# Will this change to a Trainium2 kernel pass its check?

The kernel runs 3 model parts in a row (swinl, fnetl, tinyllama) on the 8 cores of one Trainium2 chip. It is written with Tile and Bass and kept as a source tree under src/, which a build step joins into one file. The check builds it, runs it in the instruction-level simulator with the race detector on, and compares the outputs with a reference. The source before the change passes.

## The change

~~~diff
--- a/src/fnetl/norm.py
+++ b/src/fnetl/norm.py
@@ -18,19 +18,15 @@
     nc, vec, cg, x1 = net.nc, net.vec, net["f_c_a"], net.tile("f_x1")
     nc.gpsimd.tensor_tensor(x1[:], cg[:], widen(vec.cols(net, "fnetl_b_a0"), c.OWN), ALU.add)
     nc.gpsimd.tensor_tensor(x1[:], x1[:], widen(vec.cols(net, "fnetl_b_m0down"), c.OWN), ALU.add)
-def sum_on_pe(net, n):
+def add_up(net, n):
     got, z, (lo, hi) = net[f"f_got_{n}"], net.tile(f"f_z2_{n}"), c.PARTS[n]
     bank = net.banks.f32(c.KD, hi - lo)
     net.first["norm_" + n] = accumulate(net.nc, bank[:], [(net["ident"][:], got[:, r]) for r in range(8)])
     net.nc.vector.tensor_tensor(z[:], bank[:], net["f_x1"][:, :, lo:hi], ALU.add)
-def sum_on_dve(net, n):
-    got, z, (lo, hi) = net[f"f_got_{n}"], net.tile(f"f_z2_{n}"), c.PARTS[n]
-    for r in range(8):
-        net.nc.vector.tensor_tensor(z[:], got[:, r], z[:] if r else net["f_x1"][:, :, lo:hi], ALU.add)
-def norm_b(net, n, total):
+def norm_b(net, n):
     nc, z, yT, t = net.nc, net.tile(f"f_z2_{n}"), net.tile(f"f_yT_{n}"), c.PARTS[n][1] - c.PARTS[n][0]
     vec, work, rstd = net.vec, scratch(net, n), []
-    total(net, n)
+    add_up(net, n)
     yield from center_steps(net, z[:], work, vec.cols(net, "fnetl_g_b0"), c.EPS, rstd)
     nc.vector.tensor_tensor(work[1], work[1], spread(rstd[0][:], c.KD), ALU.mult)
     nc.vector.tensor_tensor(yT[:], work[1], widen(vec.cols(net, "fnetl_b_b0"), t), ALU.add)
--- a/src/fnetl/run.py
+++ b/src/fnetl/run.py
@@ -29,15 +29,15 @@
     send_part(net, "c")
     rest = Filler(chain(f_mlp.up_steps(net, "r"), f_mlp.down_steps(net, "r")))
     rest.run(24)
-    norm = f_norm.norm_b(net, "c", f_norm.sum_on_pe)
+    norm = f_norm.norm_b(net, "c")
     rest.run(next(norm))
     stream.issue("down_1", t_load.load_down(net, t_config.BLOCKS[2:]), gate=net.first["norm_c"])
     drive(chain(norm, t_mlp.norm(net)), rest)
     count = ex.gather("tn", flat(net["t_xn"]), net["t_send"][:].rearrange("p k t -> p (k t)"))
-    ex.wait("tn", count, net["t_xn"][:], block=True)
+    ex.wait("tn", count, net["t_xn"][:])
     rest.rest()
     preload(net, ACT.Silu)
-    send_part(net, "r")
+    send_part(net, "r", block=True)
     send_rows(net)
 def send_part(net, n, block=False):
     ex = net.ex
@@ -49,7 +49,7 @@
     count = ex.gather_rows("tx", net["f_rows_c"][: 8 * f_config.CRIT, :], mine)
     ex.wait("tx", count, net["f_rows_c"][:])
     yield 0
-    yield from f_norm.norm_b(net, "r", f_norm.sum_on_dve)
+    yield from f_norm.norm_b(net, "r")
     yield 0
     f_norm.turn_out(net, "r", net["f_rows_r"][: f_config.REST, 0, :])
     f_norm.send_rows(net)
~~~

## Review

The diff moves block=True from the wait on tn to send_part for part r, and makes norm_b for part r accumulate in PSUM instead of on the vector engine. What does src/fnetl/run.py show about the order of these steps and the other users of block?

~~~text
$ cat -n src/fnetl/run.py | sed -n '1,70p'
1	from itertools import chain
2	from src.common.base import ACT
3	from src.common.filler import Filler, Warm, drive, warm
4	from src.common.tables import preload
5	from src.common.views import flat
6	from src.fnetl import config as f_config, mix as f_mix, mlp as f_mlp, norm as f_norm
7	from src.swinl.run import send_rows
8	from src.tinyllama import config as t_config, load as t_load, mlp as t_mlp
9	def fnet(net, stream):
10	    ex, y = net.ex, net["s_y"]
11	    count = ex.turn("x", net["f_x"][:], y[:])
12	    ex.wait("x", count, net["f_x"][:])
13	    warm(net, 14)
14	    f_mix.mix_tokens(net)
15	    count = ex.turn("pq", net["f_pq_in"][:], net["f_pq"][:])
16	    ex.wait("pq", count, net["f_pq_in"][:])
17	    warm(net, 10)
18	    z = f_mix.mix_features(net)
19	    stream.issue("down_0", t_load.load_down(net, t_config.BLOCKS[:2]), gate=net.first["features"])
20	    drive(f_norm.norm_a(net, z), Warm(net))
21	    for n in "cr":
22	        every, h = net[f"f_h_all_{n}"], net[f"f_h_{n}"]
23	        count = ex.gather("h" + n, flat(every), h[:].rearrange("p k t -> p (k t)"))
24	        ex.wait("h" + n, count, every[:], block=n == "c")
25	    f_norm.residual(net)
26	    warm(net, 8)
27	    for steps in (f_mlp.up_steps(net, "c"), f_mlp.down_steps(net, "c")):
28	        Filler(steps).rest()
29	    send_part(net, "c")
30	    rest = Filler(chain(f_mlp.up_steps(net, "r"), f_mlp.down_steps(net, "r")))
31	    rest.run(24)
32	    norm = f_norm.norm_b(net, "c", f_norm.sum_on_pe)
33	    rest.run(next(norm))
34	    stream.issue("down_1", t_load.load_down(net, t_config.BLOCKS[2:]), gate=net.first["norm_c"])
35	    drive(chain(norm, t_mlp.norm(net)), rest)
36	    count = ex.gather("tn", flat(net["t_xn"]), net["t_send"][:].rearrange("p k t -> p (k t)"))
37	    ex.wait("tn", count, net["t_xn"][:], block=True)
38	    rest.rest()
39	    preload(net, ACT.Silu)
40	    send_part(net, "r")
41	    send_rows(net)
42	def send_part(net, n, block=False):
43	    ex = net.ex
44	    count = ex.turn("f" + n, flat(net[f"f_got_{n}"]), flat(net[f"f_part_{n}"]))
45	    ex.wait("f" + n, count, net[f"f_got_{n}"][:], block=block)
46	def hand_over(net):
47	    ex, mine = net.ex, net.tile("f_mine_c")[: f_config.CRIT, :]
48	    f_norm.turn_out(net, "c", mine)
49	    count = ex.gather_rows("tx", net["f_rows_c"][: 8 * f_config.CRIT, :], mine)
50	    ex.wait("tx", count, net["f_rows_c"][:])
51	    yield 0
52	    yield from f_norm.norm_b(net, "r", f_norm.sum_on_dve)
53	    yield 0
54	    f_norm.turn_out(net, "r", net["f_rows_r"][: f_config.REST, 0, :])
55	    f_norm.send_rows(net)
~~~

Lines 36-41 of src/fnetl/run.py put rest.rest() and part r after the wait on tn, and hand_over at 46 runs norm_b for r inside another interleaving. The lines did not show what block does nor the driver. Following ex.wait, ex.turn and banks.f32 from the diff and the listing: where are these, block and hand_over defined and used over src/?

~~~text
$ grep -rnE 'block\b|def (wait|turn|gather|gather_rows|f32|accumulate|drive)\b|hand_over|banks\.|Banks\(|Exchange\(' src
src/swinl/proj.py:9:    bank = net.banks.f32(c.HALF)
src/swinl/proj.py:40:        bank = net.banks.bf16(2, P)
src/swinl/mlp.py:18:    bank = net.banks.f32(c.HALF)
src/swinl/run.py:34:    net.banks.use(range(2))
src/swinl/run.py:54:    net.banks.use(ALL_BANKS)
src/swinl/attend.py:22:    two = net.banks.two(4, 2 * P)
src/swinl/attend.py:29:def turn(net, t, g):
src/swinl/attend.py:31:    bank = net.banks.bf16(n, P)
src/swinl/attend.py:36:    bank = net.banks.f32(c.HEADS, c.HD + 1)
src/swinl/attend.py:45:    bank = net.banks.bf16(c.KC, P)
src/swinl/qkv.py:24:        bank = net.banks.bf16(2, P)
src/swinl/qkv.py:30:    bank = net.banks.f32(2, P)
src/swinl/qkv.py:35:    bank = net.banks.f32(2, P)
src/swinl/qkv.py:43:    bank = net.banks.f32(c.C)
src/schedule.py:36:        net.ex = ex = Exchange(net, EXCHANGES, [net.tile(n) for n in received])
src/common/filler.py:7:        bank = net.banks.f32(COLS)
src/common/filler.py:25:def drive(chain, filler):
src/common/colnorm.py:10:    bank = net.banks.f32(t)
src/common/colnorm.py:16:    bank = net.banks.f32(1)
src/common/colnorm.py:23:    out = net.banks.f32(t)
src/common/banks.py:19:    def f32(self, *shape):
src/common/vectors.py:26:    def turn(self, net):
src/common/vectors.py:31:            bank = net.banks.bf16(P)
src/common/turns.py:2:    for i, block in enumerate(blocks):
src/common/turns.py:3:        rows, cols = block.shape
src/common/turns.py:4:        nc.tensor.transpose(bank[:cols, i, :rows], block, ident[:rows, :rows])
src/common/weights.py:5:        self.major, self.rest, self.block = major, rest, slice(first, first + cols)
src/common/weights.py:13:        full = net.ins[self.source][0 : self.tiles * P, self.block]
src/common/weights.py:18:            return tile, tile[0 : self.rest, 0, :], net.ins[self.source][self.tiles * P :, self.block]
src/common/matmul.py:1:def accumulate(nc, out, pairs, start=True, stop=True):
src/common/exchange.py:14:    def gather(self, name, every, mine):
src/common/exchange.py:16:    def gather_rows(self, name, every, mine):
src/common/exchange.py:18:    def turn(self, name, got, sent):
src/common/exchange.py:20:    def wait(self, name, count, *buffers, block=False):
src/common/exchange.py:21:        return self.cc.wait_inc(self.sem(name), count, acquire=list(buffers), block_collective=block)
src/common/exchange.py:36:    def swap(self, name, dst, src, block=False):
src/common/exchange.py:38:        return self.wait(name, 16, dst, block=block)
src/common/net.py:7:        self.banks = Banks(tc)
src/common/net.py:21:        self.banks.close()
src/common/pipeline.py:7:        ring = [self.net.banks.f32(*shape) for _ in range(banks)]
(60 lines in all)
~~~

The list was cut at 40 of 60 lines and did not show where hand_over is used; it gave src/common/exchange.py:18-21 for turn and wait, where block becomes block_collective, and banks.py:19 for f32. How does exchange.py choose the semaphore and the count for each named exchange?

~~~text
$ cat -n src/common/exchange.py | sed -n '1,50p'
1	from concourse.replica_groups import get_cc_xor_peer_info
2	from src.common.base import CORES, ENG, GROUPS
3	class Exchange:
4	    def __init__(self, net, names, buffers):
5	        self.net, self.slot = net, {n: i for i, n in enumerate(names)}
6	        self.held = net.tc.collective(replica_groups=GROUPS, sems=len(names), shared_outs=[b[:] for b in buffers])
7	        self.cc = self.held.__enter__()
8	        self.gains = {}
9	        self.from_others = 3 * 16 + 4 * 8
10	    def close(self):
11	        self.held.__exit__(None, None, None)
12	    def sem(self, name):
13	        return self.cc.sems[self.slot[name]]
14	    def gather(self, name, every, mine):
15	        return self.cc.remote_dma_broadcast_einops(every, mine, remote_sem=self.sem(name), repeat="R p f -> S p R f")
16	    def gather_rows(self, name, every, mine):
17	        return self.cc.remote_dma_broadcast_einops(every, mine, remote_sem=self.sem(name), repeat="R p f -> S (R p) f")
18	    def turn(self, name, got, sent):
19	        return self.cc.remote_dma_broadcast_einops(got, sent, remote_sem=self.sem(name), rearrange="R P S F -> S P R F")
20	    def wait(self, name, count, *buffers, block=False):
21	        return self.cc.wait_inc(self.sem(name), count, acquire=list(buffers), block_collective=block)
22	    def send_pieces(self, name, pieces_of, to):
23	        gains = {}
24	        for arm in self.net.tc.SwitchCoreId([ENG.Pool], n=128):
25	            rank = arm.logical % CORES
26	            pieces = pieces_of(rank)
27	            if not pieces:
28	                continue
29	            target = to(rank) if callable(to) else to
30	            peer = get_cc_xor_peer_info(arm.logical, rank ^ target)
31	            for dst, src in pieces:
32	                self.cc.remote_dma(dst, src, remote_sem=self.sem(name), pid=peer.peer_pid,
33	                                   routing_id=peer.peer_routing_id, dma_engine_mask=peer.peer_dma_mask)
34	            gains[rank] = len(pieces) * peer.peer_dma_mask.bit_count()
35	        self.gains[name] = self.gains.get(name, 0) + sum(gains.values())
36	    def swap(self, name, dst, src, block=False):
37	        self.send_pieces(name, lambda r: [(dst, src)], lambda r: r ^ 1)
38	        return self.wait(name, 16, dst, block=block)
~~~

The list of the grep gave src/common/banks.py:19 for f32, which sum_on_pe calls, and src/swinl/run.py:34 and 54 for banks.use, so the bank rotation is a second hazard. How does banks.py pick the bank?

~~~text
$ cat -n src/common/banks.py | sed -n '1,45p'
1	from concourse import bass
2	from src.common.base import BF, F32, P
3	BANK_BYTES = 2048
4	ALL_BANKS = range(8)
5	class Banks:
6	    def __init__(self, tc):
7	        self.held = tc.tile_pool(name="banks", bufs=1, space=bass.MemoryType.PSUM)
8	        self.pool = self.held.__enter__()
9	        self.use(ALL_BANKS)
10	        self.pairs = 0
11	    def use(self, banks):
12	        self.ring, self.turn = list(banks), 0
13	    def _next(self):
14	        bank = self.ring[self.turn % len(self.ring)]
15	        self.turn += 1
16	        return bank
17	    def _tile(self, shape, dtype, bank, name):
18	        return self.pool.tile([P, *shape], dtype, name=name, tag=name, offset=bank * BANK_BYTES)
19	    def f32(self, *shape):
20	        bank = self._next()
21	        return self._tile(shape, F32, bank, f"bank{bank}")
22	    def bf16(self, *shape):
23	        bank = self._next()
24	        return self._tile(shape, BF, bank, f"bank{bank}")
25	    def two(self, *shape):
26	        self.pairs += 1
27	        bank = 2 + 2 * (self.pairs % 3)
28	        return self._tile(shape, F32, bank, f"pair{bank}")
29	    def close(self):
30	        self.held.__exit__(None, None, None)
~~~

exchange.py gives one semaphore per exchange name, a count from the broadcast, and passes block_collective to wait_inc; banks.py gives the banks of its ring in turn (all 8 unless use narrows it), with f32 and bf16 tiles under one tag per bank in a one-buffer pool. Where is block_collective consumed in lib/concourse?

~~~text
$ grep -rnE 'block_collective|def wait_inc|def remote_dma_broadcast_einops|def collective\b|shared_outs' lib/concourse
(library or docs, not printed)
~~~

The grep pointed to lib/concourse/tile.py lines 600-810 for the collective and wait_inc, and to open_sends.py:656 for a message that names block_collective. How do lines 600-680 of tile.py define which exchanges a blocking wait holds back and what a non-blocking wait guarantees?

~~~text
$ cat -n lib/concourse/tile.py | sed -n '601,680p'
(library or docs, not printed)
~~~

Tile.py lines 604-631 say that the marker of a wait on one of the collective's sems executes nothing without block_collective, that its token keeps it in order with the transfers on the Pool queue, and that data readiness is declared with acquire= or acquire_for_writing=, not implied by the token; block on tn held the later sends until every peer's tn arrived. The diff and the listing of src/fnetl/run.py name f_got_r, f_rows, t_xn, f_h_all and f_z2 as tiles: where does src/ place each of them?

~~~text
$ grep -rnE 'f_got|f_rows|t_xn|f_h_all|f_z2|f_part|f_yT|t_send|EXCHANGES|f_mine' src
src/schedule.py:19:EXCHANGES = ["att", "h2", "part0", "part1", "y", "x", "pq", "hc", "hr", "fc", "fr", "tn", "tx", "fy", "tp", "ty"]
src/schedule.py:36:        net.ex = ex = Exchange(net, EXCHANGES, [net.tile(n) for n in received])
src/tinyllama/mlp.py:6:    nc, send, x, rstd = net.nc, net.tile("t_send"), net["f_yT_c"][:], []
src/tinyllama/mlp.py:13:    nc, every, h = net.nc, net["t_xn"], net.tile("t_h")
src/tinyllama/mlp.py:43:    x = net["f_rows_c"][: c.T, ds((net.pid % 4) * c.OUT, c.OUT)]
src/tinyllama/plan.py:9:    add("t_send", [P, c.IN_K, c.OWN], BF, "f_end", "t_norm")
src/tinyllama/plan.py:16:    plan.add("t_xn", [P, 8, c.IN_K, c.OWN], BF, first, "t_up")
src/tinyllama/plan.py:19:    return ["t_xn", "t_got", "t_y_all"]
src/tinyllama/run.py:25:        ex.wait("fy", ex.gains["fy"], net["f_rows_r"][:])
src/fnetl/norm.py:22:    got, z, (lo, hi) = net[f"f_got_{n}"], net.tile(f"f_z2_{n}"), c.PARTS[n]
src/fnetl/norm.py:27:    got, z, (lo, hi) = net[f"f_got_{n}"], net.tile(f"f_z2_{n}"), c.PARTS[n]
src/fnetl/norm.py:31:    nc, z, yT, t = net.nc, net.tile(f"f_z2_{n}"), net.tile(f"f_yT_{n}"), c.PARTS[n][1] - c.PARTS[n][0]
src/fnetl/norm.py:38:    nc, yT = net.nc, net[f"f_yT_{n}"]
src/fnetl/norm.py:53:    rows = net["f_rows_r"]
src/fnetl/norm.py:56:    out, rows, made = net.outs[1], net["f_rows_r"], []
src/fnetl/norm.py:61:    made.append(net.nc.sync.dma_start(out[c.CRIT0 :, :], net["f_rows_c"][: c.S - c.CRIT0, :]))
src/fnetl/mlp.py:4:    nc, every, hid, (lo, hi) = net.nc, net[f"f_h_all_{n}"], net.tile(f"f_hid_{n}"), c.PARTS[n]
src/fnetl/mlp.py:15:    nc, hid, part, t = net.nc, net[f"f_hid_{n}"], net.tile(f"f_part_{n}"), c.PARTS[n][1] - c.PARTS[n][0]
src/fnetl/plan.py:25:        add(f"f_part_{n}", [P, 8, c.KD, t], BF, "f_down", "t_up")
src/fnetl/plan.py:26:        add(f"f_z2_{n}", [P, c.KD, t], F32, "f_end", "t_up")
src/fnetl/plan.py:27:        add(f"f_yT_{n}", [P, c.KD, t], BF, "f_end", "t_up")
src/fnetl/plan.py:28:    add("f_mine_c", [P, c.D], BF, "f_end", "t_up")
src/fnetl/plan.py:33:        plan.add(f"f_h_all_{n}", [P, 8, c.KD, hi - lo], BF, first, "t_up")
src/fnetl/plan.py:34:        plan.add(f"f_got_{n}", [P, 8, c.KD, hi - lo], BF, first, "t_up")
src/fnetl/plan.py:35:    plan.add("f_rows_c", [P, c.D], BF, first, "t_end")
src/fnetl/plan.py:36:    plan.add("f_rows_r", [P, 3, c.D], BF, first, "t_end")
src/fnetl/plan.py:37:    return ["f_x", "f_pq_in", "f_h_all_c", "f_h_all_r", "f_got_c", "f_got_r", "f_rows_c", "f_rows_r"]
src/fnetl/run.py:22:        every, h = net[f"f_h_all_{n}"], net[f"f_h_{n}"]
src/fnetl/run.py:36:    count = ex.gather("tn", flat(net["t_xn"]), net["t_send"][:].rearrange("p k t -> p (k t)"))
src/fnetl/run.py:37:    ex.wait("tn", count, net["t_xn"][:], block=True)
src/fnetl/run.py:44:    count = ex.turn("f" + n, flat(net[f"f_got_{n}"]), flat(net[f"f_part_{n}"]))
src/fnetl/run.py:45:    ex.wait("f" + n, count, net[f"f_got_{n}"][:], block=block)
src/fnetl/run.py:47:    ex, mine = net.ex, net.tile("f_mine_c")[: f_config.CRIT, :]
src/fnetl/run.py:49:    count = ex.gather_rows("tx", net["f_rows_c"][: 8 * f_config.CRIT, :], mine)
src/fnetl/run.py:50:    ex.wait("tx", count, net["f_rows_c"][:])
src/fnetl/run.py:54:    f_norm.turn_out(net, "r", net["f_rows_r"][: f_config.REST, 0, :])
~~~

The grep showed the received tiles f_got, f_h_all and f_rows placed in src/fnetl/plan.py from the phase held in the parameter first, t_xn likewise in src/tinyllama/plan.py, and fc, fr and tn as separate names in schedule.py:19. What are the lifetimes and phases in src/fnetl/plan.py, and do f_z2_r, f_x1 or f_part_r end before their use?

~~~text
$ cat -n src/fnetl/plan.py | sed -n '1,37p'
1	from src.common.base import BF, F32, P
2	from src.fnetl import config as c
3	def plan_fnetl(plan):
4	    add = plan.add
5	    for name in ("cos", "sin"):
6	        add(f"f_{name}", [P, c.IN_TILES, c.S], BF, "s_attn", "s_down")
7	    add("f_first", [P, c.IN_TILES, 2, 8, c.OWN], BF, "s_up", "f_mix")
8	    c.CD.plan(plan, "s_attn", "f_mix")
9	    c.SD.plan(plan, "s_attn", "f_mix")
10	    c.WU.plan(plan, "s_attn", "t_up")
11	    c.WD.plan(plan, "s_attn", "t_up")
12	    add("f_pq", [P, 8, c.PQ], BF, "s_up", "f_mix")
13	    add("f_x1", [P, c.KD, c.OWN], F32, "f_norm", "t_up")
14	    for n in ("a", "c", "r"):
15	        t = c.OWN if n == "a" else c.PARTS[n][1] - c.PARTS[n][0]
16	        add(f"f_zb_{n}", [P, c.KD, t], BF, "f_norm", "t_up")
17	        add(f"f_c_{n}", [P, c.KD, t], F32, "f_norm", "t_up")
18	        add(f"f_sq_{n}", [P, c.KD, t], BF, "f_norm", "t_up")
19	        add(f"f_small_{n}", [P, 8], F32, "f_norm", "t_up")
20	        add(f"f_mean_{n}", [P, t], F32, "f_norm", "t_up")
21	    for n, (lo, hi) in c.PARTS.items():
22	        t = hi - lo
23	        add(f"f_h_{n}", [P, c.KD, t], BF, "f_norm", "t_up")
24	        add(f"f_hid_{n}", [P, c.KH, 8 * t], BF, "f_up", "t_up")
25	        add(f"f_part_{n}", [P, 8, c.KD, t], BF, "f_down", "t_up")
26	        add(f"f_z2_{n}", [P, c.KD, t], F32, "f_end", "t_up")
27	        add(f"f_yT_{n}", [P, c.KD, t], BF, "f_end", "t_up")
28	    add("f_mine_c", [P, c.D], BF, "f_end", "t_up")
29	def receive_fnetl(plan, first):
30	    plan.add("f_x", [P, 8, P], BF, first, "f_mix")
31	    plan.add("f_pq_in", [P, 8, c.PQ], BF, first, "f_norm")
32	    for n, (lo, hi) in c.PARTS.items():
33	        plan.add(f"f_h_all_{n}", [P, 8, c.KD, hi - lo], BF, first, "t_up")
34	        plan.add(f"f_got_{n}", [P, 8, c.KD, hi - lo], BF, first, "t_up")
35	    plan.add("f_rows_c", [P, c.D], BF, first, "t_end")
36	    plan.add("f_rows_r", [P, 3, c.D], BF, first, "t_end")
37	    return ["f_x", "f_pq_in", "f_h_all_c", "f_h_all_r", "f_got_c", "f_got_r", "f_rows_c", "f_rows_r"]
~~~

The listing of hand_over's users was cut earlier, and the grep over f_rows_r named src/tinyllama/run.py:25. Where does that file run hand_over, and with which filler?

~~~text
$ cat -n src/tinyllama/run.py | sed -n '1,40p'
1	from itertools import chain
2	from src.common.filler import warm, weave
3	from src.fnetl import norm as f_norm
4	from src.fnetl.run import hand_over
5	from src.swinl import mlp as s_mlp
6	from src.tinyllama import config as t_config, mlp as t_mlp
7	def down_steps(net):
8	    t, got, part = t_config.T, net["t_got"], net.tile("t_part")
9	    for s in t_config.SLOTS:
10	        t_mlp.down(net, s)
11	        net.ex.send_pieces("tp", lambda r: [(got[:t, r, :], part[:t, s, :])] if r != s else [], s)
12	        yield 0
13	def llama(net):
14	    ex = net.ex
15	    t_mlp.apply_gain(net)
16	    weave(chain(t_mlp.hidden(net), down_steps(net)), hand_over(net))
17	    t, got, rows = t_config.T, net["t_got"], net["t_y_all"]
18	    ex.wait("tp", ex.from_others, got[:])
19	    warm(net, 6)
20	    t_mlp.finish(net)
21	    ex.send_pieces("ty", lambda r: [(rows[:t, r, :], rows[:t, 0, :])] if r else [], 0)
22	    with net.tc.If(net.pid == 0):
23	        ex.wait("y", ex.gains["y"], net["s_y_all"][:])
24	        s_mlp.store(net)
25	        ex.wait("fy", ex.gains["fy"], net["f_rows_r"][:])
26	        f_norm.store(net)
27	        ex.wait("ty", ex.gains["ty"], rows[:])
28	        t_mlp.store(net)
~~~

src/tinyllama/run.py:16 weaves hidden and down_steps with hand_over; src/fnetl/plan.py:13, 26 and 33-34 keep f_x1, f_z2_r, f_h_all and f_got_r through t_up. One bank more per norm_b for part r could wrap the ring onto a bank held across yields. Which banks do hidden and down, named by tinyllama/run.py:10 and 16, take, and do they hold them over a yield?

~~~text
$ cat -n src/tinyllama/mlp.py | sed -n '1,62p'
1	from src.common.base import ACT, ALU, P, ds
2	from src.common.colnorm import rstd_steps, spread
3	from src.common.matmul import accumulate
4	from src.tinyllama import config as c
5	def norm(net):
6	    nc, send, x, rstd = net.nc, net.tile("t_send"), net["f_yT_c"][:], []
7	    sq, small = net["f_sq_c"][:], net["f_small_c"][:]
8	    nc.vector.tensor_tensor(sq, x, x, ALU.mult)
9	    yield 3
10	    yield from rstd_steps(net, sq, small, c.EPS, rstd)
11	    nc.vector.tensor_tensor(send[:], x, spread(rstd[0][:], c.IN_K), ALU.mult)
12	def apply_gain(net):
13	    nc, every, h = net.nc, net["t_xn"], net.tile("t_h")
14	    for k in range(c.KD):
15	        dst, src = h[:, k, :].rearrange("p (r t) -> p r t", r=8), every[:, :, k % c.IN_K, :]
16	        gain = net.vec.col(net, "tinyllama_g_m", k)
17	        if k % 4 == 3:
18	            nc.scalar.mul(dst, src, gain)
19	        else:
20	            nc.vector.tensor_scalar(dst, src, gain, None, ALU.mult)
21	def hidden(net):
22	    nc, h, hid = net.nc, net["t_h"], net.tile("t_hid")
23	    for i, (lo, n) in enumerate(c.NT):
24	        banks, gate = [], net.tile(f"t_gate{i % 2}")
25	        for w in (c.WG, c.WU):
26	            bank = net.banks.f32(c.T)
27	            accumulate(nc, bank[:n], [(w.at(net, k, slice(lo, lo + n)), h[:, k, :]) for k in range(c.KD)])
28	            banks.append(bank[:n])
29	        nc.scalar.activation(gate[:n, :], banks[0], ACT.Silu)
30	        nc.vector.tensor_tensor(hid[:n, i, :], gate[:n, :], banks[1], ALU.mult)
31	        yield 0
32	def down(net, s):
33	    nc, hid, part = net.nc, net["t_hid"], net.tile("t_part")
34	    bank, block, lo = net.banks.f32(c.OUT), c.WD[s * c.OUT // c.BLOCK], s * c.OUT % c.BLOCK
35	    accumulate(nc, bank[: c.T, :], [(hid[:n, i, :], block.at(net, i, slice(lo, lo + c.OUT))) for i, (_, n) in enumerate(c.NT)])
36	    (nc.vector.tensor_copy if s % 2 else nc.scalar.copy)(part[: c.T, s, :], bank[: c.T, :])
37	def finish(net):
38	    nc, got, ident = net.nc, net["t_got"], net["ident"][: c.T, : c.T]
39	    bank = net.banks.f32(c.OUT)
40	    own = net["t_part"][: c.T, ds(net.pid, 1), :].rearrange("t a n -> t (a n)")
41	    pairs = [(ident, own)] + [(ident, got[: c.T, r, :]) for r in range(8)]
42	    accumulate(nc, bank[: c.T, :], pairs)
43	    x = net["f_rows_c"][: c.T, ds((net.pid % 4) * c.OUT, c.OUT)]
44	    net.first["finish"] = nc.vector.tensor_tensor(net["t_y_all"][: c.T, 0, :], bank[: c.T, :], x, ALU.add)
45	def store(net):
46	    net.nc.sync.dma_start(net.outs[2][:, :].rearrange("t (r n) -> t r n", n=c.OUT), net["t_y_all"][: c.T])
~~~

hidden at src/tinyllama/mlp.py:25-31 and down at 34-36 read their banks before a yield, so the extra bank in add_up cannot land inside a bank that they hold. It must still fit the 2048 bytes of banks.py:3 as [P, KD, hi - lo] in f32. Which KD and PARTS does src/fnetl/config.py, imported by fnetl/plan.py, set?

~~~text
$ cat -n src/fnetl/config.py | sed -n '1,45p'
1	from src.common.base import ALL, CORES
2	from src.common.weights import Weight
3	S, D, HID = 384, 1024, 4096
4	IN_TILES = 3
5	FIRST_SLOT = 5
6	OWN, CRIT, REST = 48, 12, 36
7	CRIT0 = S - CORES * CRIT
8	PARTS = {"c": (0, CRIT), "r": (CRIT, OWN)}
9	KD = D // 128
10	H = HID // CORES
11	KH = H // 128
12	EPS = 1e-06
13	PQ = 160
14	SHARDS = {"fnetl_w_m0up": (None, ALL), "fnetl_b_m0up": (ALL,), "fnetl_w_m0down": (ALL, None)}
15	VECTORS = [("fnetl_g_a0", D), ("fnetl_b_a0", D), ("fnetl_b_m0up", H), ("fnetl_b_m0down", D), ("fnetl_g_b0", D), ("fnetl_b_b0", D)]
16	CD = Weight("f_cd", "fnetl_cos_d", KD, D, 4)
17	SD = Weight("f_sd", "fnetl_sin_d", KD, D, 4)
18	WU = Weight("f_wu", "fnetl_w_m0up", KD, H, 8)
19	WD = Weight("f_wd", "fnetl_w_m0down", KH, D, 4)
~~~

KD is 8 and part r spans 12 to 48, so the bank takes 8 times 36 times 4, 1152 bytes, inside 2048. Still open is the fr send, which no longer follows an executed tn wait: do src/schedule.py's lines around 19 and 36 place the received tiles from the collective's start, so that f_got_r at a slow peer is already reserved?

~~~text
$ cat -n src/schedule.py | sed -n '1,70p'
1	from src.common.arena import Plan
2	from src.common.consts import plan_consts
3	from src.common.exchange import Exchange
4	from src.common.net import Net
5	from src.common.pipeline import Pipeline
6	from src.common.stream import Stream
7	from src.common.vectors import Vectors, VectorSet
8	from src.fnetl import config as f_config
9	from src.fnetl.plan import plan_fnetl, receive_fnetl
10	from src.fnetl.run import fnet
11	from src.swinl import config as s_config
12	from src.swinl.plan import plan_swinl, receive_swinl
13	from src.swinl.run import start, swin
14	from src.tinyllama import config as t_config
15	from src.tinyllama.plan import plan_tinyllama, receive_tinyllama
16	from src.tinyllama.run import llama
17	STAGES = ["s_load", "s_qkv", "s_attn", "s_proj", "s_up", "s_down", "s_out",
18	          "f_mix", "f_norm", "f_up", "f_down", "f_end", "t_norm", "t_up", "t_down", "t_end"]
19	EXCHANGES = ["att", "h2", "part0", "part1", "y", "x", "pq", "hc", "hr", "fc", "fr", "tn", "tx", "fy", "tp", "ty"]
20	def make_plan(vec):
21	    plan = Plan(STAGES)
22	    plan_consts(plan, STAGES[0], STAGES[-1])
23	    vec.plan(plan, STAGES[0], STAGES[-1])
24	    for add in (plan_swinl, plan_fnetl, plan_tinyllama):
25	        add(plan)
26	    received = [name for add in (receive_swinl, receive_fnetl, receive_tinyllama) for name in add(plan, STAGES[0])]
27	    return plan, received
28	def run(tc, ins, outs):
29	    vec = VectorSet(Vectors("vf", **s_config.FIRST), Vectors("va", **s_config.EARLY), Vectors("vb", **s_config.LATE), Vectors("vc", tile=f_config.VECTORS + t_config.VECTORS))
30	    plan, received = make_plan(vec)
31	    with tc.manual_schedule():
32	        net = Net(tc, ins, outs, plan)
33	        net.vec = vec
34	        stream, net.pipeline = Stream(net), Pipeline(net)
35	        start(net, stream)
36	        net.ex = ex = Exchange(net, EXCHANGES, [net.tile(n) for n in received])
37	        swin(net, stream)
38	        fnet(net, stream)
39	        llama(net)
40	        ex.close()
41	        net.close()
~~~

src/schedule.py:26 places each received tile from STAGES[0], so f_got_r, t_xn and the f_rows tiles are reserved when the Exchange starts at line 36; line 31 uses a manual schedule. Still not shown are weave, colnorm's banks over yields, t_got's placement and the code of the race detector. Do the moved block and the bank sum hold in the simulator?

## Verdict

1. The change moves the executed Pool wait from tn to fr (src/fnetl/run.py:37, 40) and sums part r on PE into a bank instead of on the vector engine into f_z2_r.
2. Sends after the wait: tn formerly held back fr, the swinl rows and the later sends; now no executed wait on tn holds any of them, and the fr send at line 44 goes ahead of the fr wait. Its target f_got_r is reserved from STAGES[0] through t_up (schedule.py:26, fnetl/plan.py:34), so no earlier tile of a slow peer lies there. Later sends wait for fr, which each peer issues after tn.
3. Counts: fr and tn have separate semaphores (schedule.py:19, exchange.py:12-13), and readers of t_xn still acquire tn at line 37.
4. Blocking: the fr send stands ahead of its own wait, and rest.rest() at line 38 precedes both, so no core needs work queued behind the wait to send.
5. Bank size: 8 times 36 times 4 is 1152 bytes, inside 2048 (config.py:6-9, banks.py:3).
6. Bank rotation weighs most, because hand_over is woven with hidden and down_steps (tinyllama/run.py:16). hidden and down read their banks before yielding (mlp.py:25-36); add_up reads its bank before the first yield. The extra bank therefore only shifts the ring. Whether colnorm holds banks over yields was not read and stays open, but those banks are taken after add_up. Likely harmless.
7. Outcome: passes.

Forecast: passes.

## The check

~~~text
tile_stack_swinl_fnetl_tinyllama.py: 40 modules, 1214 lines
Relative error of output 0 in the simulator: 4.279e-03
Relative error of output 1 in the simulator: 5.220e-03
Relative error of output 2 in the simulator: 6.718e-03
1 passed
~~~

## What the pass rests on

The check passed with relative errors of 4.279e-03, 5.220e-03 and 6.718e-03, so the moved block and the bank sum hold in the run; colnorm and weave stay unread. The earlier grep gave lib/concourse/tile.py:727-806 for wait_inc. Which instructions does its docstring hold back through acquire, and which through block_collective?

~~~text
$ cat -n lib/concourse/tile.py | sed -n '727,806p'
(library or docs, not printed)
~~~

The docstring of wait_inc says that a core's later reads and writes of the buffers in acquire= wait for the arrivals, and that the same holds for that core's writes to any SBUF write block shared by these buffers, and that with block_collective=True Pool itself waits until the semaphore reaches the count before it issues what the same collective sends, signals or waits for afterwards. The acquire of f_got_r therefore guards the new PE reads. Does any code refuse a shared output that is sent but not acquired, and which checks report such a read?

~~~text
$ grep -rnE 'never acquired|not acquired|without acquir|unacquired|potentially conflicting|RaceCondition\b|uninitialized' lib/concourse
(library or docs, not printed)
~~~

The grep over lib/concourse named the RaceCondition classes and the uninitialized-read check of the simulator, and these lines showed no refusal of an unacquired buffer. The acquire of f_got_r is therefore left as the guard to test, with the Pool block kept. Does the kernel fail when part r's wait names no buffer, and which check reports it?

The acquire of f_got_r in the fr wait at src/fnetl/run.py:45 makes the PE accumulation in add_up wait for the peers' parts. The executed Pool wait holds this collective's later operations on Pool, and the docstring of wait_inc lists no PE read among what block_collective holds back. With the buffer no longer named for part r, and the block, count and order unchanged, the matmuls of part r should read f_got_r with nothing ordering them after the peers' writes, so the race detector should likely raise a RaceCondition on that tile.

~~~diff
--- a/src/fnetl/run.py
+++ b/src/fnetl/run.py
@@ -42,7 +42,7 @@
 def send_part(net, n, block=False):
     ex = net.ex
     count = ex.turn("f" + n, flat(net[f"f_got_{n}"]), flat(net[f"f_part_{n}"]))
-    ex.wait("f" + n, count, net[f"f_got_{n}"][:], block=block)
+    ex.wait("f" + n, count, *([] if n == "r" else [net[f"f_got_{n}"][:]]), block=block)
 def hand_over(net):
     ex, mine = net.ex, net.tile("f_mine_c")[: f_config.CRIT, :]
     f_norm.turn_out(net, "c", mine)
~~~

The build likely succeeds, and the run should fail with a RaceCondition between the peers' writes to f_got_r and the PE matmul that reads it; an uninitialized-read report is the less likely form.

~~~text
tile_stack_swinl_fnetl_tinyllama.py: 40 modules, 1214 lines
E   concourse.bass_interp.WorkerRaceCondition: Worker process crashed during simulation: 1 (exit code 1), 2 (exit code 1), 3 (exit code 1), 4 (exit code 1), 5 (exit code 1), 6 (exit code 1), 7 (exit code 1), 8 (exit code 1)
E   Worker 1 raised bass_rust.RaceCondition: Multi-core race on f_got_r_217: prior op issued by core 0, current op issued by core 0 (detected on core 0)
E   READ(f_got_r_217) without proper synchronization with prior op WRITE(f_got_r_217) that updates collective_10_88 to 2, but this READ only waited on collective_10_88 >= 0.
E   Prior Instruction I-2131 :  PL RemoteDMABroadcastHostgenTriggerAnt wait:S[Activation_88]>=63 out=[dt.bfloat16@f_got_r_217_set:[[2304, 128], [1, 2304]]] in=[dt.bfloat16@f_part_r_2059_set:[[2304, 128], [1, 2304]]] contiguous_bytes=576 remote_sem=129 remote_sem_name=collective_10_88 local_sem_update=SyncUpdate(sync_type='semaphore', id=142, ant_name='DMAHOSTGEN3_88', update_mode='sem-add-imm', update_value=16, update_reg=None) src_stride_d=576 src_stride_i=262144 src_stride_j=0 dst_stride_s=576 dst_stride_i=262144 dst_stride_j=0 dim_i=128 dim_j=1 dst_shared=False cce=0 cce_dtype=0 replica_group_size=8 port_peer_only=False  layer=timed_kernel
E   Current Instruction I-2361 :  PE Matmult wait:S[DMAHOSTGEN3_88]>=48 out=[dt.float32@bank5_2360_set:[[288, 128], [1, 288]]] in=[dt.bfloat16@f_got_r_217_set:[[2304, 128], [1, 288]], dt.bfloat16@ident_184_set:[[128, 128], [1, 128]]] start_tensor_calc=True stop_tensor_calc=False tile_size=(128, 128) tile_position=(0, 0) ldweights=False  layer=timed_kernel
E   Prior WRITE AP: PhysicalAccessPattern(ap=[[2304, 128], [1, 288]], offset=0, dtype=dt.bfloat16, dynamic_ap_info=None, memref='f_got_r_217', memsetref='f_got_r_217_set', shape_register=None, bass_ap=None)
E   Current READ AP: PhysicalAccessPattern(ap=[[2304, 128], [1, 288]], offset=0, dtype=dt.bfloat16, dynamic_ap_info=None, memref='f_got_r_217', memsetref='f_got_r_217_set', shape_register=None, bass_ap=None)
E   Shadow view of prior WRITE:1157
E   Shadow view of current READ:1157
E   Prior Instruction Traceback:
E     File "test_sim_stack_swinl_fnetl_tinyllama.py", line 1161, in test_tile_stack_swinl_fnetl_tinyllama
E       _rtest()
E     File "test_sim_stack_swinl_fnetl_tinyllama.py", line 867, in test_tile_stack_swinl_fnetl_tinyllama
E       _ret = tile_stack_swinl_fnetl_tinyllama_kernel(tc, ins, outs)
E     File "src/main.py:8, in tile_stack_swinl_fnetl_tinyllama_kernel
E       schedule__run(tc, ins, outs)
E     File "src/schedule.py:38, in schedule__run
E       fnetl_run__fnet(net, stream)
E     File "src/fnetl/run.py:40, in fnetl_run__fnet
E       fnetl_run__send_part(net, "r", block=True)
E     File "src/fnetl/run.py:44, in fnetl_run__send_part
E       count = ex.turn("f" + n, common_views__flat(net[f"f_got_{n}"]), common_views__flat(net[f"f_part_{n}"]))
E     File "src/common/exchange.py:19, in turn
E       return self.cc.remote_dma_broadcast_einops(got, sent, remote_sem=self.sem(name), rearrange="R P S F -> S P R F")
E     File "concourse/tile.py", line 989, in remote_dma_broadcast_einops
E     File "concourse/bass.py", line 830, in remote_dma_broadcast_einops
E   Current Instruction Traceback:
E     File "test_sim_stack_swinl_fnetl_tinyllama.py", line 1161, in test_tile_stack_swinl_fnetl_tinyllama
E       _rtest()
E     File "test_sim_stack_swinl_fnetl_tinyllama.py", line 867, in test_tile_stack_swinl_fnetl_tinyllama
E       _ret = tile_stack_swinl_fnetl_tinyllama_kernel(tc, ins, outs)
E     File "src/main.py:8, in tile_stack_swinl_fnetl_tinyllama_kernel
E       schedule__run(tc, ins, outs)
E     File "src/schedule.py:39, in schedule__run
E       tinyllama_run__llama(net)
E     File "src/tinyllama/run.py:16, in tinyllama_run__llama
E       common_filler__weave(tinyllama_run__chain(tinyllama_mlp__hidden(net), tinyllama_run__down_steps(net)), fnetl_run__hand_over(net))
E     File "src/common/filler.py:31, in common_filler__weave
...
E     File "src/common/matmul.py:3, in common_matmul__accumulate
E       made = [nc.tensor.matmul(out, left, right, start=start and i == 0, stop=stop and i == n - 1)
E   caused by RuntimeError: in instruction I-2361: OpDebugInfo(OpDebugInfoData { op_name: None, tensorizer_id: None, filename: Some("tile_stack_swinl_fnetl_tinyllama.py"), lineno: Some(592), bass_funcname: Some("common_matmul__accumulate"), kernel_name: Some("test_tile_stack_swinl_fnetl_tinyllama:timed_kernel"), 
E   (The other workers' errors are in this exception's `raised`, and on stderr.)
1 failed
~~~

## Why

In the changed kernel, add_up in src/fnetl/norm.py sums part r with PE matmuls that read f_got_r, and the fr wait at src/fnetl/run.py:45 names that tile. That version passed. With the name removed for part r and block=True kept, the run failed with a RaceCondition: on core 0 the PE Matmult had waited for DMAHOSTGEN3_88, but only for collective_10_88 >= 0, while core 0's own broadcast, which wrote f_got_r, updates that semaphore to 2. The pair of runs isolates the acquire. No run isolates the move of block from tn to fr or the extra PSUM bank; the pass shows them only together.

Here the reads of f_got_r held where the fr wait named that tile; with the name gone they raced, although block=True stayed on that wait.

Read before the verdict: src/fnetl/run.py:1-70, src/common/exchange.py:1-50, src/common/banks.py:1-45, lib/concourse/tile.py:601-680, src/fnetl/plan.py:1-37, src/tinyllama/run.py:1-40, src/tinyllama/mlp.py:1-62, src/fnetl/config.py:1-45, src/schedule.py:1-70.
